# Will this change to a Trainium2 kernel pass its check?

The kernel runs 4 model parts in a row (aimv2, gmlpb, mamba370, rnnt) on the 8 cores of one Trainium2 chip. It is written with Tile and Bass and kept as a source tree under src/, which a build step joins into one file. The check builds it, runs it in the instruction-level simulator with the race detector on, and compares the outputs with a reference. The source before the change passes.

## The change

~~~diff
--- a/src/aimv2/mlp.py
+++ b/src/aimv2/mlp.py
@@ -45,6 +45,7 @@
         for _ in range(3):
             next(steps)
         env.background("rest", 2)
+        env.background("c", 1)
         next(steps)
         return self.y0T
     def project(self, half, banks):
--- a/src/aimv2/oproj.py
+++ b/src/aimv2/oproj.py
@@ -1,27 +1,32 @@
 from src.aimv2.config import D, DK, HEADS, PARTS
 from src.common.env import ACT, ALU
 from src.common.norms import rsqrt
-def oproj(env, part, w_o, got, xT, vec, banks, rms_bank):
+HALF = DK // 2
+def products(env, part, w_o, got, banks):
+    n, out = PARTS[part][0], []
+    for j in range(2):
+        ps = env.bank(banks[j], [128, HALF, n])
+        for d in range(HALF):
+            at = 128 * (HALF * j + d)
+            for k in range(HEADS):
+                env.nc.tensor.matmul(ps[:, d, :], w_o[:, k, at : at + 128], got[:, k, :], start=k == 0, stop=k == HEADS - 1)
+        out.append(ps)
+    return out
+def normed(env, part, products, xT, vec, bank):
     nc, n = env.nc, PARTS[part][0]
     x2, xg, sq, rs = (env.tile(f"{k}_{part}") for k in ("x2", "xg", "sq", "rs"))
     h2 = env.exchange.tiles["h2_ab"] if part == "ab" else env.tile("h2_c")
-    total, half = env.bank(rms_bank, [128, n]), DK // 2
-    for j in range(2):
-        ps, cut = env.bank(banks[j], [128, half, n]), slice(half * j, half * j + half)
-        for d in range(half):
-            at = 128 * (half * j + d)
-            for k in range(HEADS):
-                nc.tensor.matmul(ps[:, d, :], w_o[:, k, at : at + 128], got[:, k, :], start=k == 0, stop=k == HEADS - 1)
+    total, cuts = env.bank(bank, [128, n]), [slice(HALF * j, HALF * j + HALF) for j in range(2)]
+    for cut, ps in zip(cuts, products):
         nc.vector.tensor_tensor(out=x2[:, cut], in0=ps[:], in1=xT[:, cut], op=ALU.add)
         nc.scalar.activation(out=sq[:, cut], in_=x2[:, cut], func=ACT.Square)
-        for d in range(half * j, half * j + half):
+        for d in range(cut.start, cut.stop):
             nc.vector.tensor_scalar(out=xg[:, d, :], in0=x2[:, d, :], scalar1=vec.col("g_m", d), scalar2=None, op0=ALU.mult)
     for d in range(DK):
         nc.tensor.matmul(total[:], env.consts.ones[:], sq[:, d, :], start=d == 0, stop=d == DK - 1)
     rsqrt(env, rs[:], total[:], 1.0 / D)
     own = h2[:, 0] if part == "ab" else h2[:]
-    for j in range(2):
-        cut = slice(half * j, half * j + half)
-        nc.vector.tensor_tensor(out=own[:, cut], in0=xg[:, cut], in1=rs[:].unsqueeze(1).to_broadcast([128, half, n]), op=ALU.mult)
+    for cut in cuts:
+        nc.vector.tensor_tensor(out=own[:, cut], in0=xg[:, cut], in1=rs[:].unsqueeze(1).to_broadcast([128, HALF, n]), op=ALU.mult)
     return x2, h2
 
--- a/src/aimv2/stages.py
+++ b/src/aimv2/stages.py
@@ -4,7 +4,7 @@
 from src.aimv2.mlp import Mlp
 from src.aimv2.mlp_tp import MlpTp
 from src.aimv2.norm_in import NormIn, own_x, own_xT
-from src.aimv2.oproj import oproj
+from src.aimv2.oproj import normed, products
 from src.aimv2.qkv import Qkv
 from src.common.vectors import Vectors
 class Aimv2:
@@ -39,7 +39,7 @@
         self.vec.turn(4)
     def cross(self):
         env = self.env
-        self.x2, self.h2 = oproj(env, "ab", self.w_o, self.got, self.xT["ab"], self.vec, [0, 1], 2)
+        self.x2, self.h2 = normed(env, "ab", products(env, "ab", self.w_o, self.got, (0, 1)), self.xT["ab"], self.vec, 2)
         env.exchange.swap(self.h2[:, 1], self.h2[:, 0])
         env.background.add("c", in_background(env, self.qkv, self.mix["c"], (8, 9)))
         env.background.add("c", self.rest_of_c())
@@ -57,7 +57,9 @@
         env, got = self.env, self.env.exchange.tiles["got_c"]
         env.exchange.broadcast(got[:], self.mix["c"][:], rearrange="R p S k -> S p R k")
         yield
-        x2, h2 = oproj(env, "c", self.w_o, got, self.xT["c"], self.vec, [4, 5], 6)
+        ps = products(env, "c", self.w_o, got, (6, 7))
+        yield
+        x2, h2 = normed(env, "c", ps, self.xT["c"], self.vec, 4)
         yield
         yield from self.tp.run(x2, h2)
         for half in range(2):
--- a/src/gmlpb/stages.py
+++ b/src/gmlpb/stages.py
@@ -16,13 +16,13 @@
         h, tmp = env.tile("g_h"), [env.tile(f"g_ln_{n}") for n in ("c", "sq", "rs")]
         for _ in layer_norm(env, env.banks([0, 1]), h[:], env.y0T[:, :DK, :], tmp, DK, D):
             warm(env, 3, 2)
-        use(env, GELU)
         for k in range(DK):
             g, b = vec.col("g_a", k), vec.col("b_a", k)
             if k % 2:
                 nc.scalar.activation(out=h[:, k, :], in_=h[:, k, :], func=ACT.Identity, scale=g, bias=b)
             else:
                 nc.vector.tensor_scalar(out=h[:, k, :], in0=h[:, k, :], scalar1=g, scalar2=b, op0=ALU.mult, op1=ALU.add)
+        use(env, GELU)
         self.h = h
     def project(self, first_rows):
         env = self.env
@@ -31,7 +31,7 @@
         env.exchange.broadcast(self.side[:], nrm[:], rearrange="R p (S c) -> S p R c")
         self.u = env.tile("g_u")
         env.background("rest", 1)
-        gate_half(env, self.prm, self.h, self.u, 0, CT // 2, (3, 6, 7))
+        gate_half(env, self.prm, self.h, self.u, 0, CT // 2, (2, 3))
         first_rows()
         env.background("c", 2)
     def spatial(self):
--- a/src/schedule.py
+++ b/src/schedule.py
@@ -55,7 +55,7 @@
             gmlpb.spatial()
             gmlpb.prm.load_out()
             bg("c", 1)
-            warm(env, 10, 3)
+            warm(env, 16, 3)
             gmlpb.finish()
             mamba.enter()
             bg.finish("m")
~~~

## Review

The diff moves background steps, splits oproj into products and normed, and changes PSUM banks for part c from 4, 5, 6 to 6, 7, 4. The hunk in src/schedule.py touches one warm call. In what order do the stages, the background queues and the finish calls run around that hunk?

~~~text
$ cat -n src/schedule.py | sed -n '1,80p'
1	from concourse import mybir
2	from src.aimv2 import mlp_tp
3	from src.aimv2 import plan as aimv2_plan
4	from src.aimv2.emit import store
5	from src.aimv2.stages import Aimv2
6	from src.common import consts, vectors
7	from src.common.background import Background, warm
8	from src.common.env import Env
9	from src.common.exchange import Exchange
10	from src.common.pipeline import Pipeline
11	from src.common.sends import Outbox
12	from src.common.stream import Stream
13	from src.gmlpb import plan as gmlpb_plan
14	from src.gmlpb.stages import Gmlpb
15	from src.mamba370 import plan as mamba_plan
16	from src.mamba370.stages import Mamba
17	from src.rnnt import plan as rnnt_plan
18	from src.rnnt.stages import Rnnt
19	E = mybir.EngineType
20	STAGES = "start a_norm a_qkv a_att a_oproj a_mlp a_mlp2 g_in g_spat g_out m_in m_mix m_out r_in r_rec r_mlp end".split()
21	REMOTE = "got_ab got_c h2_ab part_got0 part_got1 g_side_all g_got m_h_all m_y1T_all m_got".split()
22	def run(tc, ins, outs):
23	    bufs = consts.BUFS | aimv2_plan.bufs() | gmlpb_plan.bufs() | mamba_plan.bufs() | rnnt_plan.bufs()
24	    with Env(tc, ins, outs, STAGES, bufs) as env:
25	        env.stream, env.background, env.pipeline = Stream(env), Background(), Pipeline(env)
26	        env.outbox = [Outbox(env, i) for i in range(4)]
27	        bg = env.background
28	        env.boxes = mlp_tp.boxes(env)
29	        env.exchange = Exchange(env, REMOTE, [o.box for o in env.outbox] + env.boxes, 20)
30	        with env.exchange.open(), tc.manual_schedule(engines={E.PE, E.Activation, E.DVE, E.SP}):
31	            vectors.clear_rows(env, ("aimv2", "gmlpb", "mamba", "rnnt", "long_row", "short_row", "tiny_row"))
32	            env.consts = consts.Consts(env)
33	            aimv2, gmlpb, mamba, rnnt = Aimv2(env), Gmlpb(env), Mamba(env), Rnnt(env)
34	            aimv2.attend(gmlpb.prm.load_early)
35	            gmlpb.prm.gains((5, 6, 7))
36	            warm(env, 5, 4)
37	            aimv2.cross()
38	            for layer in (mamba, rnnt):
39	                layer.prm.load_small()
40	            stores = list(gmlpb.prm.turn_pos(range(4), (4, 5, 6, 7)))
41	            for keep in stores + list(gmlpb.prm.turn_pos((4, 5), (4, 5))):
42	                keep()
43	            gmlpb.prm.vec.turn(6)
44	            warm(env, 8, 4)
45	            bg.add("rest", aimv2.rest())
46	            aimv2.feed_forward(gmlpb.prm.load_in)
47	            env.stream.hold(aimv2.mlp.last)
48	            mamba.prm.load()
49	            gmlpb.prm.sort_pos()
50	            gmlpb.norm()
51	            gmlpb.project(aimv2.first_rows)
52	            bg.add("m", mamba.prm.prepare())
53	            bg("m", 5)
54	            warm(env, 8, 2)
55	            gmlpb.spatial()
56	            gmlpb.prm.load_out()
57	            bg("c", 1)
58	            warm(env, 10, 3)
59	            gmlpb.finish()
60	            mamba.enter()
61	            bg.finish("m")
62	            bg("c", 8)
63	            mamba.scan()
64	            mamba.prm.load_out(0, 16)
65	            rnnt.prm.fetch("w_in", "w_back")
66	            for _ in mamba.prm.prepare_out(0, 16):
67	                pass
68	            bg("c", 8)
69	            mamba.finish()
70	            gmlpb.emit()
71	            bg.finish("rest")
72	            rnnt.prm.fetch("w_o", "w_mup", "w_mdown")
73	            bg.add("y2", mamba.rest())
74	            rnnt.recur()
75	            store(env, "ab", 0)
76	            env.outbox[1].store([lambda t: t[:, :]])
77	            rnnt.finish()
78	            env.outbox[2].store([lambda t: t[:, :]])
79	            for half in range(2):
80	                store(env, "c", half)
~~~

The order is cross, feed_forward, gmlpb.norm, gmlpb.project, spatial, then bg("c", 1), finish and two bg("c", 8), at lines 37 to 69. The diff splits the part-c generator in src/aimv2/stages.py with one more yield. Which steps does that generator hold?

~~~text
$ cat -n src/aimv2/stages.py | sed -n '1,80p'
1	from src.aimv2.attention import in_background, pipelined
2	from src.aimv2.config import PARTS
3	from src.aimv2.emit import rows, send
4	from src.aimv2.mlp import Mlp
5	from src.aimv2.mlp_tp import MlpTp
6	from src.aimv2.norm_in import NormIn, own_x, own_xT
7	from src.aimv2.oproj import oproj
8	from src.aimv2.qkv import Qkv
9	from src.common.vectors import Vectors
10	class Aimv2:
11	    def __init__(self, env):
12	        self.env, ins = env, env.ins
13	        self.vec = Vectors(env, "aimv2", [("g_m", ins["aimv2_g_m"], 128)])
14	        self.qkv, self.mlp, self.tp = Qkv(env), Mlp(env), MlpTp(env)
15	    def attend(self, load_pos):
16	        env, qkv = self.env, self.qkv
17	        norm = NormIn(env, qkv)
18	        norm.load([0, 1])
19	        qkv.load_gain()
20	        for key, tiles in (("k", (2, 3)), ("q", (4, 5)), ("v", (6, 7, 8, 9))):
21	            qkv.load(key)
22	            norm.load(tiles)
23	        env.load_pid()
24	        own = {"ab": own_x(env, "ab")}
25	        self.vec.load()
26	        self.mlp.load_up(0, 2)
27	        self.w_o, self.got, self.mix = env.tile("w_o"), env.exchange.tiles["got_ab"], {p: env.tile(f"mix_{p}") for p in PARTS}
28	        env.stream.weights(self.w_o, (self.w_o[:], env.ins["aimv2_w_o"].rearrange("(k p) d -> p k d", p=128)))
29	        own["c"] = own_x(env, "c")
30	        load_pos()
31	        self.mlp.load_up(2, 3)
32	        self.mlp.load_down(0)
33	        self.xT = {}
34	        norm.run(lambda: self.xT.update(ab=own_xT(env, "ab", own["ab"], 0)))
35	        for n in pipelined(env, qkv, [(self.mix["ab"], i) for i in range(6)] + [(self.mix["c"], i) for i in (6, 7)]):
36	            if n == 6:
37	                env.exchange.broadcast(self.got[:], self.mix["ab"][:], rearrange="R p S k -> S p R k")
38	        self.xT["c"] = own_xT(env, "c", own["c"], 3)
39	        self.vec.turn(4)
40	    def cross(self):
41	        env = self.env
42	        self.x2, self.h2 = oproj(env, "ab", self.w_o, self.got, self.xT["ab"], self.vec, [0, 1], 2)
43	        env.exchange.swap(self.h2[:, 1], self.h2[:, 0])
44	        env.background.add("c", in_background(env, self.qkv, self.mix["c"], (8, 9)))
45	        env.background.add("c", self.rest_of_c())
46	    def feed_forward(self, load):
47	        self.env.y0T = self.mlp.run(self.h2, self.x2, {0: (load, lambda: self.mlp.load_down(1)), 4: (self.tp.load,)})
48	    def first_rows(self):
49	        self.env.y0_rows = rows(self.env, "ab", self.env.y0T, 0, 3)
50	    def rest(self):
51	        env = self.env
52	        yield from self.mlp.project(1, (4, 5))
53	        send(env, "ab", env.y0_rows, 0)
54	        send(env, "ab", rows(env, "ab", env.y0T, 1, 7), 1)
55	        yield
56	    def rest_of_c(self):
57	        env, got = self.env, self.env.exchange.tiles["got_c"]
58	        env.exchange.broadcast(got[:], self.mix["c"][:], rearrange="R p S k -> S p R k")
59	        yield
60	        x2, h2 = oproj(env, "c", self.w_o, got, self.xT["c"], self.vec, [4, 5], 6)
61	        yield
62	        yield from self.tp.run(x2, h2)
63	        for half in range(2):
64	            send(env, "c", rows(env, "c", self.tp.y0T, half, 5), half)
65	            yield
~~~

The diff calls env.background("c", 1), warm(env, 16, 3), use and env.bank. The definitions of these names and their callers decide what runs when. Where in src/ are the background calls, in_background and warm, and where are the bank functions and use defined?

~~~text
$ grep -rnE 'background|bg\(|def (warm|bank|banks|use|tile|rsqrt)\b|warm\(' src
src/aimv2/stages.py:1:from src.aimv2.attention import in_background, pipelined
src/aimv2/stages.py:44:        env.background.add("c", in_background(env, self.qkv, self.mix["c"], (8, 9)))
src/aimv2/stages.py:45:        env.background.add("c", self.rest_of_c())
src/aimv2/norm_in.py:4:from src.common.background import warm
src/aimv2/norm_in.py:45:        warm(env, 5)
src/aimv2/norm_in.py:57:                warm(env, (5, 9, 3)[n])
src/aimv2/mlp.py:41:            env.background("c", 0 if m == 0 else 2 if m + 1 == HT else 1)
src/aimv2/mlp.py:47:        env.background("rest", 2)
src/aimv2/attention.py:73:def in_background(env, qkv, mix, tiles):
src/schedule.py:7:from src.common.background import Background, warm
src/schedule.py:25:        env.stream, env.background, env.pipeline = Stream(env), Background(), Pipeline(env)
src/schedule.py:27:        bg = env.background
src/schedule.py:36:            warm(env, 5, 4)
src/schedule.py:44:            warm(env, 8, 4)
src/schedule.py:53:            bg("m", 5)
src/schedule.py:54:            warm(env, 8, 2)
src/schedule.py:57:            bg("c", 1)
src/schedule.py:58:            warm(env, 10, 3)
src/schedule.py:62:            bg("c", 8)
src/schedule.py:68:            bg("c", 8)
src/common/arena.py:40:    def tile(self, name, shape=None):
src/common/arena.py:45:    def bank(self, i, shape, dtype=F32):
src/common/arena.py:51:    def tile(self, shape, dtype=F32):
src/common/tables.py:3:def use(env, name):
src/common/env.py:21:    def banks(self, banks):
src/common/background.py:16:def warm(env, n, bank=7):
src/common/norms.py:3:def rsqrt(env, out, in_, scale):
src/gmlpb/stages.py:1:from src.common.background import warm
src/gmlpb/stages.py:18:            warm(env, 3, 2)
src/gmlpb/stages.py:33:        env.background("rest", 1)
src/gmlpb/stages.py:36:        env.background("c", 2)
src/gmlpb/stages.py:43:        env.background("rest", 1)
src/mamba370/mix.py:62:            env.background("c", 2)
src/rnnt/recur.py:5:    nc, trail, bg = env.nc, env.tile("r_trail"), env.background
src/rnnt/recur.py:32:        bg("y2", 1)
src/rnnt/recur.py:33:        bg("c", 0 if i < 3 else 2 if i < 7 else 1)
src/rnnt/mlp.py:2:from src.common.background import warm
src/rnnt/mlp.py:8:    nc, col, banks, bg = env.nc, prm.vec.col, env.banks([0, 1, 2, 3]), env.background
src/rnnt/mlp.py:21:            warm(env, 4, 6)
src/rnnt/mlp.py:23:            warm(env, 5, 6)
~~~

rest_of_c (src/aimv2/stages.py:56-65) yields after the broadcast and again after oproj; the grep shows background steps in mlp.py:41 and 47, gmlpb/stages.py:33, 36 and 43, mix.py:62 and recur.py:33. How many "c" steps does the up-projection loop take, and which banks does the code after mlp.py:47 hold?

~~~text
$ cat -n src/aimv2/mlp.py | sed -n '1,70p'
1	from concourse import bass
2	from src.aimv2.config import DK, HT, LOADS
3	from src.common.env import ACT, ALU
4	from src.common.tables import EXP_TANH, LOG_EXP, use
5	N = 96
6	COLS = 128 * HT
7	def silu_times(env, out, tmp, gate, up):
8	    nc = env.nc
9	    nc.scalar.activation(out=tmp, in_=gate, func=ACT.Tanh, scale=0.5)
10	    nc.vector.scalar_tensor_tensor(out=tmp, in0=tmp, scalar=1.0, in1=gate, op0=ALU.add, op1=ALU.mult)
11	    nc.vector.scalar_tensor_tensor(out=out, in0=tmp, scalar=0.5, in1=up, op0=ALU.mult, op1=ALU.mult)
12	class Mlp:
13	    def __init__(self, env):
14	        self.env, self.w, self.down = env, [], {}
15	    def load_up(self, first, last):
16	        env, at = self.env, (self.env.pid % 2) * COLS
17	        src = [env.ins[f"aimv2_w_{n}"] for n in ("gate", "up")]
18	        for i in range(first, last):
19	            m0, n = LOADS[i]
20	            w = env.tile(f"w_gu{i}")
21	            env.stream.weights(w, *((w[:, j], src[j][:, bass.ds(at + 128 * m0, 128 * n)].rearrange("(k p) h -> p k h", p=128)) for j in range(2)))
22	            self.w += [(w, m) for m in range(n)]
23	    def load_down(self, half):
24	        w, at = self.env.tile(f"w_dn{half}"), (self.env.pid % 2) * COLS
25	        src = self.env.ins["aimv2_w_down"][bass.ds(at, COLS), 512 * half : 512 * half + 512]
26	        self.env.stream.weights(w, (w[:], src.rearrange("(h p) d -> p h d", p=128)))
27	        self.down[half] = w
28	    def run(self, h2, x2, loads):
29	        env, nc, banks = self.env, self.env.nc, self.env.banks([0, 1])
30	        self.hid, self.y0T, self.x2 = env.tile("hid_ab"), env.tile("y0T_ab"), x2
31	        use(env, EXP_TANH)
32	        for m, (w, i) in enumerate(self.w):
33	            ps = banks.tile([128, 2, 2, N])
34	            for j in range(2):
35	                for k in range(DK):
36	                    ins = nc.tensor.matmul(ps[:, j], w[:, j, k, 128 * i : 128 * i + 128], h2[:, :, k, :], start=k == 0, stop=k == DK - 1)
37	            if m == 0:
38	                env.stream.hold(ins)
39	            for load in loads.get(m, ()):
40	                load()
41	            env.background("c", 0 if m == 0 else 2 if m + 1 == HT else 1)
42	            silu_times(env, self.hid[:, m], env.tile("act_ab")[:], ps[:, 0], ps[:, 1])
43	        use(env, LOG_EXP)
44	        steps = self.project(0, (2, 3))
45	        for _ in range(3):
46	            next(steps)
47	        env.background("rest", 2)
48	        next(steps)
49	        return self.y0T
50	    def project(self, half, banks):
51	        env, nc = self.env, self.env.nc
52	        accs = [env.bank(b, [128, 2, 2, N]) for b in banks]
53	        for m in range(HT):
54	            for d in range(4):
55	                nc.tensor.matmul(accs[d // 2][:, d % 2], self.down[half][:, m, 128 * d : 128 * d + 128], self.hid[:, m], start=m == 0 and d % 2 == 0, stop=m == HT - 1 and d % 2 == 1)
56	            if m == HT // 2:
57	                yield
58	        yield
59	        mine, theirs, got = env.tile(f"part_own{half}"), env.tile(f"part_peer{half}"), env.exchange.tiles[f"part_got{half}"]
60	        for j, acc in enumerate(accs):
61	            cut = slice(2 * j, 2 * j + 2)
62	            (nc.scalar.copy if j else nc.vector.tensor_copy)(out=theirs[:, cut], in_=acc[:, :, 1])
63	        env.exchange.swap(got[:], theirs[:])
64	        for j, acc in enumerate(accs):
65	            cut, at = slice(2 * j, 2 * j + 2), 4 * half + 2 * j
66	            nc.vector.tensor_tensor(out=mine[:, cut], in0=acc[:, :, 0], in1=self.x2[:, at : at + 2], op=ALU.add)
67	        yield
68	        self.last = nc.vector.tensor_tensor(out=self.y0T[:, 4 * half : 4 * half + 4], in0=mine[:], in1=got[:], op=ALU.add)
69	        yield
~~~

Line 41 of src/aimv2/mlp.py gives 0 steps at m == 0, 2 at m + 1 == HT and 1 otherwise; after background("rest", 2) the generator from src/aimv2/stages.py:52 holds banks 4 and 5 with its sums complete at the yield of line 58. How many steps and which banks does in_background, first in queue "c", use?

~~~text
$ cat -n src/aimv2/attention.py | sed -n '20,92p'
20	    def top_of_row(self):
21	        self.env.nc.vector.tensor_reduce(out=self.bias, in_=self.s[:, :T], axis=AX.X, op=ALU.max, negate=True)
22	    def exp(self):
23	        self.p, self.pt = self.env.tile("att_p"), self.env.tile("att_pt")
24	        self.env.nc.scalar.activation(out=self.p[:], in_=self.s[:, :T], func=ACT.Exp, bias=self.bias, accum_out=self.total)
25	    def turn(self):
26	        nc, self.ps = self.env.nc, [self.env.bank(b, [128, 8, 128], BF16) for b in self.t_banks]
27	        for h, ps in enumerate(self.ps):
28	            for j in range(HALF):
29	                nc.tensor.transpose(out=ps[:, j, :], in_=self.p[:, 128 * (HALF * h + j) : 128 * (HALF * h + j + 1)], identity=self.env.consts.ident[:])
30	            nc.vector.tensor_copy(out=self.pt[:, HALF * h : HALF * h + HALF, :], in_=ps[:, :HALF, :])
31	    def values(self):
32	        nc = self.env.nc
33	        self.acc = self.ps[1][:, HALF : HALF + 2, :].rearrange("p a b -> p (a b)").bitcast(F32)
34	        for j in range(TILES):
35	            nc.tensor.matmul(self.acc, self.pt[:, j, :], self.qkv.v[:, j, :], start=j == 0, stop=j == TILES - 1)
36	    def inverse(self):
37	        self.env.nc.vector.reciprocal(out=self.inv, in_=self.total)
38	    def divide(self):
39	        self.o = self.env.tile("att_o")
40	        self.env.nc.scalar.activation(out=self.o[:], in_=self.acc, func=ACT.Copy, scale=self.inv)
41	    def turn_back(self, bank):
42	        self.back = bank[:, HALF + 2, :]
43	        self.env.nc.tensor.transpose(out=self.back, in_=self.o[:], identity=self.env.consts.ident[:])
44	    def emit(self):
45	        self.env.nc.scalar.copy(out=self.out, in_=self.back.rearrange("p (c n) -> p c n", c=self.out.shape[1]))
46	def pipelined(env, qkv, jobs):
47	    blocks = [Block(env, qkv, mix, i, 3 * (n % 2), (6, 7)) for n, (mix, i) in enumerate(jobs)]
48	    for b in blocks[:2]:
49	        b.scores()
50	        b.top_of_row()
51	    blocks[0].exp()
52	    qkv.values_left()
53	    blocks[1].exp()
54	    qkv.queries_left()
55	    for n, b in enumerate(blocks):
56	        if n and n + 1 < len(blocks):
57	            blocks[n + 1].exp()
58	        b.turn()
59	        b.inverse()
60	        if n:
61	            blocks[n - 1].turn_back(b.ps[0])
62	        if n + 2 < len(blocks):
63	            blocks[n + 2].scores()
64	            blocks[n + 2].top_of_row()
65	        b.values()
66	        if n:
67	            blocks[n - 1].emit()
68	        b.divide()
69	        yield n
70	    b.turn_back(b.ps[1])
71	    b.emit()
72	    yield n + 1
73	def in_background(env, qkv, mix, tiles):
74	    for i in tiles:
75	        b = Block(env, qkv, mix, i, 4, (7, 7))
76	        b.scores()
77	        b.top_of_row()
78	        yield
79	        b.exp()
80	        yield
81	        b.turn()
82	        yield
83	        b.values()
84	        b.inverse()
85	        b.divide()
86	        yield
87	        b.turn_back(b.ps[1])
88	        b.emit()
89	        yield
~~~

in_background has five yields for each of two tiles, so 10 steps; line 75 hands Block the bank numbers 4 and 7. The eleventh "c" step is the broadcast of stages.py:58; its place depends on HT, printed in no line yet. Where is LOADS set, and which lines of src/ name PSUM banks, of which 4, 6 and 7 may collide with the split oproj?

~~~text
$ grep -rnE '^(HT|LOADS|HALF|PARTS|DK|CT)\b|import .*\bHT\b|env\.banks?\(|bank=|\(env, banks|gains\(|sort_pos|turn_pos|\.turn\(' src
src/aimv2/stages.py:39:        self.vec.turn(4)
src/aimv2/config.py:8:PARTS = {"ab": (A + B, range(0, 6)), "c": (C, range(6, 10))}
src/aimv2/config.py:10:LOADS = [(0, 4), (4, 4), (8, 3)]
src/aimv2/norm_in.py:12:        self.env, self.qkv, self.banks = env, qkv, env.banks([0, 1])
src/aimv2/norm_in.py:51:            self.turn()
src/aimv2/norm_in.py:72:    ps = env.bank(bank, [128, DK, rows], BF16)
src/aimv2/mlp.py:2:from src.aimv2.config import DK, HT, LOADS
src/aimv2/mlp.py:29:        env, nc, banks = self.env, self.env.nc, self.env.banks([0, 1])
src/aimv2/mlp.py:52:        accs = [env.bank(b, [128, 2, 2, N]) for b in banks]
src/aimv2/mlp_tp.py:29:            ps = [env.bank(b, [128, CORES, C]) for b in (4, 5)]
src/aimv2/mlp_tp.py:37:        banks, part = env.banks([4, 5]), env.tile("part_c")
src/aimv2/mlp_tp.py:48:        ps = env.bank(4, [128, DK, C])
src/aimv2/plan.py:1:from src.aimv2.config import DK, E, HEADS, HT, LOADS, PARTS, T, TILES
src/aimv2/attention.py:5:HALF = TILES // 2
src/aimv2/attention.py:16:        self.s, st = env.bank(self.s_bank, [128, 1536]), env.tile("att_s")
src/aimv2/attention.py:26:        nc, self.ps = self.env.nc, [self.env.bank(b, [128, 8, 128], BF16) for b in self.t_banks]
src/aimv2/attention.py:58:        b.turn()
src/aimv2/attention.py:81:        b.turn()
src/aimv2/qkv.py:8:        self.banks = env.banks([2, 3, 4, 5])
src/aimv2/qkv.py:29:        nc, ps = self.env.nc, self.env.bank(bank, [128, 4, E])
src/aimv2/qkv.py:47:        self.banks = self.env.banks([7, 6])
src/aimv2/emit.py:6:    ps, y = env.bank(bank, [n, 4, 128], BF16), env.tile(f"y0_{part}{half}")
src/aimv2/oproj.py:8:    total, half = env.bank(rms_bank, [128, n]), DK // 2
src/aimv2/oproj.py:10:        ps, cut = env.bank(banks[j], [128, half, n]), slice(half * j, half * j + half)
src/schedule.py:35:            gmlpb.prm.gains((5, 6, 7))
src/schedule.py:40:            stores = list(gmlpb.prm.turn_pos(range(4), (4, 5, 6, 7)))
src/schedule.py:41:            for keep in stores + list(gmlpb.prm.turn_pos((4, 5), (4, 5))):
src/schedule.py:43:            gmlpb.prm.vec.turn(6)
src/schedule.py:49:            gmlpb.prm.sort_pos()
src/common/rows.py:5:    ps = env.bank(bank, [p, n])
src/common/vectors.py:21:        ps = self.env.bank(bank, [128, 128], BF16)
src/common/background.py:16:def warm(env, n, bank=7):
src/common/background.py:17:    ps = env.bank(bank, [128, 512])
src/common/norms.py:17:def layer_norm(env, banks, out, x, tmp, nk, size):
src/common/norms.py:26:    rms_scale(env, banks.tile([128, shape[2]])[:], sq[:], rs[:], c[:], nk, size)
src/gmlpb/params.py:30:    def turn_pos(self, tiles, banks):
src/gmlpb/params.py:33:            ps = env.bank(bank, [128, T], BF16)
src/gmlpb/params.py:37:    def sort_pos(self):
src/gmlpb/params.py:44:    def gains(self, banks):
src/gmlpb/stages.py:17:        for _ in layer_norm(env, env.banks([0, 1]), h[:], env.y0T[:, :DK, :], tmp, DK, D):
(68 lines in all)
~~~

LOADS in config.py:10 holds 4, 4 and 3 tiles, hence 11 values of m; the loop spends 0 + 9 + 2 = 11 steps, ending at the got_c broadcast, and the new step likely runs products on banks 6 and 7. The diff cuts the banks of gate_half from three to (2, 3). How does gate_half, used in src/gmlpb/stages.py, consume its bank list?

~~~text
$ cat -n src/gmlpb/project.py | sed -n '1,50p'
1	from src.common.env import ACT, ALU
2	from src.common.norms import rsqrt_small
3	from src.common.rows import add_row
4	from src.gmlpb.config import CT, DK, HALF, N, P
5	def side_half(env, prm, h):
6	    nc = env.nc
7	    side, st, mv, rs, nrm = (env.tile(f"g_{n}") for n in ("side", "st", "mv", "rs", "nrm"))
8	    for j in range(3):
9	        ps, cut = env.bank(j, [N, 512]), slice(512 * j, 512 * j + 512)
10	        add_row(env, ps[:], prm.rows, cut, start=True, stop=False)
11	        for k in range(DK):
12	            nc.tensor.matmul(ps[:], h[:, k, :], prm.w_in[:, 1, k, cut], start=False, stop=k == DK - 1)
13	        nc.scalar.activation(out=side[:, cut], in_=ps[:], func=ACT.Gelu_apprx_tanh)
14	        nc.vector.bn_stats(out=st[:, j, :], in_=side[:, cut])
15	    nc.vector.bn_aggr(out=mv[:], in_=st[:])
16	    rsqrt_small(env, rs[:], mv[:, 1:2], 1.0)
17	    nc.vector.tensor_scalar(out=nrm[:], in0=side[:], scalar1=mv[:, 0:1], scalar2=rs[:], op0=ALU.subtract, op1=ALU.mult)
18	    for j, op in ((0, ALU.mult), (1, ALU.add)):
19	        nc.vector.tensor_tensor(out=nrm[:], in0=nrm[:], in1=prm.gain[:, j, :], op=op)
20	    return nrm
21	def gate_half(env, prm, h, u, first, last, banks):
22	    nc = env.nc
23	    def product(c):
24	        def run(ps):
25	            for k in range(DK):
26	                ins = nc.tensor.matmul(ps[:], prm.w_in[:, 0, k, P * c : P * c + P], h[:, k, :], start=k == 0, stop=k == DK - 1)
27	            return ins
28	        return run
29	    def copy(c):
30	        return lambda eng, ps: eng.activation(out=u[:, c, :], in_=ps[:], func=ACT.Gelu_apprx_tanh, bias=prm.vec.col("b_in", c, P))
31	    tiles = [env.bank(b, [P, N]) for b in banks]
32	    env.pipeline.run("gate", tiles, [("act", product(c), copy(c)) for c in range(first, last)], [h, u, prm.w_in, prm.vec.cols])
~~~

gate_half takes one bank tile per name and passes the list to env.pipeline.run at line 32, while side_half holds banks 0, 1 and 2 (line 9). Whether two tiles suffice depends on that class, imported in src/schedule.py:10. How does it size its counts and slots?

~~~text
$ cat -n src/common/pipeline.py | sed -n '1,80p'
1	class Pipeline:
2	    def __init__(self, env):
3	        tc, nc = env.tc, env.nc
4	        self.env, self.made = env, tc.alloc_semaphore("made")
5	        self.engines = {"act": nc.scalar, "dve": nc.vector}
6	        self.out = {name: tc.alloc_semaphore(f"out_{name}") for name in self.engines}
7	    def run(self, name, tiles, jobs, sbuf):
8	        pe, count, freed, done = self.env.nc.tensor, dict.fromkeys(self.engines, 0), {}, {}
9	        with self.env.tc.tile_critical(name=name, done=done):
10	            for i, (eng, product, copy) in enumerate(jobs):
11	                slot = i % len(tiles)
12	                if slot in freed:
13	                    pe.wait_ge(*freed[slot])
14	                product(tiles[slot]).then_inc(self.made, 1)
15	                self.engines[eng].wait_ge(self.made, i + 1)
16	                copy(self.engines[eng], tiles[slot]).then_inc(self.out[eng], 1)
17	                count[eng] += 1
18	                freed[slot] = (self.out[eng], count[eng])
19	            for eng, n in count.items():
20	                if n:
21	                    done[self.out[eng], n] = [*tiles, *sbuf]
22	            done[self.made, len(jobs)] = [*tiles, *sbuf]
~~~

Each slot is guarded by pe.wait_ge on the count of its own copy (lines 11 to 18), which works for any tile count, and the closing counts follow the jobs, not the tiles. The bank tiles come through env.bank, grep-listed in src/common/arena.py:45. How are banks placed and reused?

~~~text
$ cat -n src/common/arena.py | sed -n '1,80p'
1	from dataclasses import dataclass
2	from math import prod
3	from concourse import mybir
4	BF16, F32 = mybir.dt.bfloat16, mybir.dt.float32
5	LIMIT, BANK = 208 * 1024, 2048
6	@dataclass
7	class Buf:
8	    shape: list
9	    dtype: object
10	    born: str
11	    dies: str
12	    slots: int = 1
13	    @property
14	    def bytes(self):
15	        size = prod(self.shape[1:]) * (2 if self.dtype == BF16 else 4)
16	        return (size + 31) // 32 * 32 * self.slots
17	def first_fit(bufs, stages, key):
18	    at, done = {}, []
19	    for name, b in sorted(bufs.items(), key=key):
20	        lo, hi = stages.index(b.born), stages.index(b.dies)
21	        assert lo <= hi, name
22	        off = 0
23	        for o, size, l, h in sorted(done):
24	            if l <= hi and lo <= h and o < off + b.bytes and off < o + size:
25	                off = o + size
26	        at[name] = off
27	        done.append((off, b.bytes, lo, hi))
28	    return max(o + s for o, s, _, _ in done), at
29	def place(bufs, stages):
30	    span = lambda b: stages.index(b.dies) - stages.index(b.born) + 1
31	    keys = [lambda kv: (-kv[1].bytes, kv[0]), lambda kv: (-kv[1].bytes * span(kv[1]), kv[0]), lambda kv: (-span(kv[1]), -kv[1].bytes, kv[0])]
32	    keys += [lambda kv: (kv[1].bytes < 4096, -span(kv[1]), -kv[1].bytes, kv[0]), lambda kv: (kv[1].bytes < 8192, stages.index(kv[1].born), -kv[1].bytes, kv[0])]
33	    top, at = min((first_fit(bufs, stages, k) for k in keys), key=lambda r: r[0])
34	    assert top <= LIMIT, f"SBUF plan needs {top} of {LIMIT} bytes"
35	    return at
36	class Arena:
37	    def __init__(self, env, stages, bufs):
38	        self.bufs, self.at, self.count = bufs, place(bufs, stages), {}
39	        self.sbuf, self.psum = env.pool("arena"), env.psum_pool("banks")
40	    def tile(self, name, shape=None):
41	        b, n = self.bufs[name], self.count.get(name, 0)
42	        self.count[name] = n + 1
43	        off = self.at[name] + b.bytes // b.slots * (n % b.slots)
44	        return self.sbuf.tile(list(shape or b.shape), b.dtype, offset=off, name=f"{name}_{n}")
45	    def bank(self, i, shape, dtype=F32):
46	        n = self.count[i] = self.count.get(i, 0) + 1
47	        return self.psum.tile(list(shape), dtype, offset=BANK * i, name=f"bank{i}_{n}")
48	class Banks:
49	    def __init__(self, arena, banks):
50	        self.arena, self.banks, self.n = arena, list(banks), 0
51	    def tile(self, shape, dtype=F32):
52	        self.n += 1
53	        return self.arena.bank(self.banks[(self.n - 1) % len(self.banks)], shape, dtype)
~~~

A bank tile sits at 2048 times its number (arena.py:45-47), with no second slot, so the products in 6 and 7 must stay untouched until normed reads them. The earlier grep was cut before mamba370 and the rest of gmlpb. Does mamba.prm.load, sort_pos or another call between mlp.py:48 and the background step of gmlpb/stages.py:36 take bank 6 or 7, and what sets the moved GELU table?

~~~text
$ grep -rnE 'def (load|sort_pos|prepare|use)\(|\.bank\(|env\.banks\(|(GELU|LOG_EXP|EXP_TANH)\b.*=|(GELU|EXP)\)|[Tt]able_' src
src/aimv2/norm_in.py:12:        self.env, self.qkv, self.banks = env, qkv, env.banks([0, 1])
src/aimv2/norm_in.py:14:    def load(self, tiles):
src/aimv2/norm_in.py:44:        use(env, LOG_EXP)
src/aimv2/norm_in.py:72:    ps = env.bank(bank, [128, DK, rows], BF16)
src/aimv2/mlp.py:29:        env, nc, banks = self.env, self.env.nc, self.env.banks([0, 1])
src/aimv2/mlp.py:43:        use(env, LOG_EXP)
src/aimv2/mlp.py:52:        accs = [env.bank(b, [128, 2, 2, N]) for b in banks]
src/aimv2/mlp_tp.py:12:    def load(self):
src/aimv2/mlp_tp.py:29:            ps = [env.bank(b, [128, CORES, C]) for b in (4, 5)]
src/aimv2/mlp_tp.py:37:        banks, part = env.banks([4, 5]), env.tile("part_c")
src/aimv2/mlp_tp.py:48:        ps = env.bank(4, [128, DK, C])
src/aimv2/attention.py:16:        self.s, st = env.bank(self.s_bank, [128, 1536]), env.tile("att_s")
src/aimv2/attention.py:26:        nc, self.ps = self.env.nc, [self.env.bank(b, [128, 8, 128], BF16) for b in self.t_banks]
src/aimv2/qkv.py:8:        self.banks = env.banks([2, 3, 4, 5])
src/aimv2/qkv.py:9:    def load(self, key):
src/aimv2/qkv.py:29:        nc, ps = self.env.nc, self.env.bank(bank, [128, 4, E])
src/aimv2/qkv.py:47:        self.banks = self.env.banks([7, 6])
src/aimv2/emit.py:6:    ps, y = env.bank(bank, [n, 4, 128], BF16), env.tile(f"y0_{part}{half}")
src/aimv2/oproj.py:8:    total, half = env.bank(rms_bank, [128, n]), DK // 2
src/aimv2/oproj.py:10:        ps, cut = env.bank(banks[j], [128, half, n]), slice(half * j, half * j + half)
src/common/arena.py:53:        return self.arena.bank(self.banks[(self.n - 1) % len(self.banks)], shape, dtype)
src/common/stream.py:8:    def load(self, dst, src):
src/common/tables.py:1:LOG_EXP, EXP_TANH = "natural_log_exp_and_others", "exp_and_others"
src/common/tables.py:2:GELU, SILU, SIGMOID = "gelu_apprx_tanh_and_others", "silu_and_others", "sigmoid_and_others"
src/common/tables.py:3:def use(env, name):
src/common/tables.py:6:        env.nc.scalar.preload_act_table_set(name)
src/common/rows.py:5:    ps = env.bank(bank, [p, n])
src/common/vectors.py:16:    def load(self):
src/common/vectors.py:21:        ps = self.env.bank(bank, [128, 128], BF16)
src/common/background.py:17:    ps = env.bank(bank, [128, 512])
src/common/norms.py:4:    use(env, LOG_EXP)
src/gmlpb/params.py:33:            ps = env.bank(bank, [128, T], BF16)
src/gmlpb/params.py:37:    def sort_pos(self):
src/gmlpb/stages.py:17:        for _ in layer_norm(env, env.banks([0, 1]), h[:], env.y0T[:, :DK, :], tmp, DK, D):
src/gmlpb/stages.py:19:        use(env, GELU)
src/gmlpb/project.py:9:        ps, cut = env.bank(j, [N, 512]), slice(512 * j, 512 * j + 512)
src/gmlpb/project.py:31:    tiles = [env.bank(b, [P, N]) for b in banks]
src/gmlpb/out.py:5:    nc, y1, prod, ps = env.nc, env.tile("y1"), env.tile("g_prod"), env.bank(0, [N, D])
src/gmlpb/spatial.py:6:    accs = [(h, s0, n, at, env.bank(2 * h + j, [P, CORES, n])) for h in range(2) for j, (s0, n, at) in enumerate(((0, A, 0), (B0, B, A)))]
src/mamba370/params.py:25:    def load(self):
(63 lines in all)
~~~

Of the users of banks shown, 6 and 7 appear between mlp.py:48 and gmlpb/stages.py:36 in none; the list was cut short of its 63 lines, so mamba.prm.load is known only as params.py:25. The gate now lends bank 2 and 3 to env.pipeline.run inside tile_critical (pipeline.py:9). Where do the docs say how a critical section waits for earlier users of such tiles?

~~~text
$ grep -rnE 'tile_critical|critical.*(wait|depend|engine|semaphore|clear|done)' docs
(library or docs, not printed)
~~~

The products of part c now stand on the PE queue right after mlp.py:47, one step after the got_c broadcast of stages.py:58, and before the gmlpb work. The exchange object built at src/schedule.py:29 decides whether that wait can be met. Who increments and who waits for broadcast and swap, and with which counts?

~~~text
$ cat -n src/common/exchange.py | sed -n '1,80p'
1	from contextlib import contextmanager
2	from concourse import mybir
3	from concourse.replica_groups import get_cc_xor_peer_info
4	from src.common.tokens import CORES
5	GROUP = [list(range(CORES))]
6	ARMS = 128
7	POOL = mybir.EngineType.Pool
8	class Exchange:
9	    def __init__(self, env, tiles, boxes, sems):
10	        self.env, self.n, self.sems = env, 0, sems
11	        self.tiles = {n: env.tile(n) for n in tiles}
12	        self.outs = [t[:] for t in self.tiles.values()] + [b[:] for b in boxes]
13	    @contextmanager
14	    def open(self):
15	        with self.env.tc.collective(replica_groups=GROUP, shared_outs=self.outs, sems=self.sems) as self.cc:
16	            yield
17	    def sem(self):
18	        self.n += 1
19	        return self.cc.sems[self.n - 1]
20	    def broadcast(self, dst, src, **pattern):
21	        sem = self.sem()
22	        inc = self.cc.remote_dma_broadcast_einops(dst, src, remote_sem=sem, **pattern)
23	        self.cc.wait_inc(sem, inc, acquire=[dst])
24	    def swap(self, dst, src):
25	        sem = self.sem()
26	        for arm in self.env.tc.SwitchCoreId([POOL], n=ARMS):
27	            self.point(arm.logical, 1, dst, src, sem)
28	        self.cc.wait_inc(sem, get_cc_xor_peer_info(0, 1).peer_dma_mask.bit_count(), acquire=[dst])
29	    def point(self, core, xor, dst, src, sem):
30	        peer = get_cc_xor_peer_info(core, xor)
31	        self.cc.remote_dma(dst, src, remote_sem=sem, pid=peer.peer_pid, routing_id=peer.peer_routing_id, dma_engine_mask=peer.peer_dma_mask)
~~~

Each sem of broadcast and swap is taken once from cc.sems (exchange.py:17-31), with its own wait_inc, and the change adds none. The docs grep pointed to 02-tile.md:118-140; those lines were not read, so the entry stays open. Does the changed kernel pass?

## Verdict

1. The change runs one "c" step after mlp.py:47. LOADS gives 4 + 4 + 3 = 11 values of m, so line 41 spends 0 + 9 + 2 = 11 steps: 10 from in_background (two tiles, five yields each) and the got_c broadcast. The new step is therefore products; the two steps at gmlpb/stages.py:36 become normed and the first of tp.run, formerly oproj and the same tp.run step.
2. Banks 6 and 7: the background attention ends both uses (4 to 6 for scores, 7 for transposes) by step 10. Until normed, printed users take 0 to 3: layer_norm, warm, side_half, gate_half now in (2, 3), rows in 3. The unread mamba.prm.load is open, likely only DMA.
3. Bank 4: rest's sums are copied in the step before gate_half (mlp.py:60-66), before normed asks for bank 4. mlp_tp takes 4 and 5 later.
4. Two gate slots: pipeline.py:12-18 waits per slot, and the closing counts follow the jobs. Entry waits on bank 2 and 3 were not read; open, likely kept by Tile.
5. Deadlock: PE waits earlier for got_c, but its broadcast is issued beforehand and each transfer has its own semaphore (exchange.py:17-31). The Pool queue's order was not read; the weightiest open risk, likely harmless.
6. The table: rsqrt calls use(LOG_EXP) in norms.py:4; Identity likely works under it.

Forecast: passes.

## The check

~~~text
tile_stack_aimv2_gmlpb_mamba370_rnnt.py: 50 modules, 1723 lines
Relative error of output 0 in the simulator: 3.546e-03
Relative error of output 1 in the simulator: 5.654e-03
Relative error of output 2 in the simulator: 7.380e-03
Relative error of output 3 in the simulator: 8.677e-03
1 passed
~~~

## What the pass rests on

The changed kernel passes; all four relative errors are below 1e-2. Its safety likely rests most on gate_half keeping off banks 6 and 7, since the unread products lie there from mlp.py:48 to normed. When does a tile of a pool with offset= release its slot, and what becomes of a read traced after an overlapping tile was requested?

~~~text
$ grep -rnE 'offset=|release.*(last|overlap|older)|overlap.*(tile|releas)|waiting for tile slot' docs/trainium-docs/programming-models/02-tile.md
(library or docs, not printed)
~~~

The docs page 02-tile.md says at line 48 that tiles placed with offset= may overlap, and that Tile holds back the first write to a tile until the last use of every tile that was written before it on the same bytes. A gate on banks 6 and 7 would then wait for the later normed. In src/aimv2/emit.py, does rows, which first_rows runs between them, tie DVE to a PE transpose behind the gate?

~~~text
$ cat -n src/aimv2/emit.py | sed -n '1,25p'
1	from src.aimv2.config import PARTS
2	from src.common.arena import BF16
3	from src.common.tokens import A, B, B0, C, C0, CORES
4	def rows(env, part, y0T, half, bank):
5	    nc, n = env.nc, PARTS[part][0]
6	    ps, y = env.bank(bank, [n, 4, 128], BF16), env.tile(f"y0_{part}{half}")
7	    for k in range(4):
8	        nc.tensor.transpose(out=ps[:, k, :], in_=y0T[:, 4 * half + k, :], identity=env.consts.ident[:])
9	    nc.vector.tensor_copy(out=y[:], in_=ps[:].rearrange("p k d -> p (k d)"))
10	    return y
11	def send(env, part, y, half):
12	    cols = slice(512 * half, 512 * half + 512)
13	    parts = [(y[at : at + n, :], lambda out, r, n=n, base=base: out[base + n * r : base + n * r + n, cols]) for at, n, base in {"ab": ((0, A, 0), (A, B, B0)), "c": ((0, C, C0),)}[part]]
14	    env.outbox[0].send(parts)
15	def store(env, part, half):
16	    lo, hi = {"ab": (0, C0), "c": (C0, C0 + CORES * C)}[part]
17	    env.outbox[0].store([lambda t: t[lo:hi, 512 * half : 512 * half + 512]])
~~~

rows runs in first_rows, and the generator queue decides where normed stands. In src/common/background.py, does a call such as env.background("c", 2) run the steps at once, in trace order after gate_half, so that the reads of the products follow the gate?

~~~text
$ cat -n src/common/background.py | sed -n '1,30p'
1	class Background:
2	    def __init__(self):
3	        self.chains = {}
4	    def add(self, name, gen):
5	        self.chains.setdefault(name, []).append(gen)
6	    def __call__(self, name, n=1):
7	        chain = self.chains.get(name, [])
8	        while n and chain:
9	            try:
10	                next(chain[0])
11	                n -= 1
12	            except StopIteration:
13	                chain.pop(0)
14	    def finish(self, name):
15	        self(name, 10**6)
16	def warm(env, n, bank=7):
17	    ps = env.bank(bank, [128, 512])
18	    for i in range(n):
19	        env.nc.tensor.matmul(ps[:], env.consts.ident[:], env.consts.tri[:], start=i == 0, stop=i == n - 1)
~~~

rows has a DVE copy of PE transposes (emit.py:8-9), and Background runs its steps at once, so normed is traced after gate_half and first_rows. How does the build or the run end when gate_half again borrows banks 6 and 7 while the products of part c lie there unread?

The bank list (2, 3) keeps gate_half off banks 6 and 7, where products writes before gmlpb.project and which normed reads on DVE only after gate_half and first_rows. With (3, 6, 7), the gate's first PE write to bank 6 must wait for the last use of the product tile, the DVE add. On DVE that add stands behind the copy of rows (emit.py:9), which waits for PE transposes traced after the gate. With PE and DVE kept in traced order, this closes a cycle of waits, so Tile's scheduler should report a deadlock at the build.

~~~diff
--- a/src/gmlpb/stages.py
+++ b/src/gmlpb/stages.py
@@ -31,7 +31,7 @@
         env.exchange.broadcast(self.side[:], nrm[:], rearrange="R p (S c) -> S p R c")
         self.u = env.tile("g_u")
         env.background("rest", 1)
-        gate_half(env, self.prm, self.h, self.u, 0, CT // 2, (2, 3))
+        gate_half(env, self.prm, self.h, self.u, 0, CT // 2, (3, 6, 7))
         first_rows()
         env.background("c", 2)
     def spatial(self):
~~~

Deadlock: the build should end in Tile's scheduler with a message on a tile slot or release of a bank 6 or bank 7 tile, with the gate section waiting; the 8 cores should never run.

~~~text
tile_stack_aimv2_gmlpb_mamba370_rnnt.py: 50 modules, 1723 lines
E   concourse.bass_interp.DeadlockException: Deadlock detected!
E   Tile bank6_17_2216 (needed by I-5998, InstRemoteWaitInc from src/common/pipeline.py:9) is waiting for a slot of tag 'offset=12288 bytes=2048 bufs=1 align_bytes=32' of pool 'banks' (bufs=1); all of that tag's slots are held by bank6_16_1920.
E   Tile m_u_0_2609 (needed by I-2612, InstMemset from src/mamba370/project.py:9) is waiting for a slot of tag 'offset=89120 bytes=4128 bufs=1 align_bytes=32' of pool 'arena' (bufs=1); live tiles on the bytes of that tag's free slots: g_h_0_2009.
E   If the tiles on a line above must be live at the same time, raise bufs= for their tag or give some of them another tag.
E   If tiles on the same bytes must be live at the same time, give one of them other bytes, for example with offset= or a larger ring window.
Core 0 deadlocked waiting for tile slot bank6_17_2216 (space=PSUM, bytes=262144, tag=Some("offset=12288 bytes=2048 bufs=1 align_bytes=32_banks_98")) in I-5998
Core 0 deadlocked waiting for tile slot m_u_0_2609 (space=SB, bytes=528384, tag=Some("offset=89120 bytes=4128 bufs=1 align_bytes=32_arena_95")) in I-2612
(cores stuck: [0]; every core's waits and its program are in check.log)
1 failed
~~~

## Why

In the changed src/aimv2/stages.py, products writes part c to banks 6 and 7 in the background step after src/aimv2/mlp.py:47, and normed reads them on DVE in a step traced after gate_half and first_rows. With that gate_half on banks 2 and 3 the kernel passed. With only (3, 6, 7) restored, Tile's scheduler deadlocked at the build: bank6_17_2216, needed at src/common/pipeline.py:9, waited for the slot held by bank6_16_1920. The message does not print the rest of the cycle; the DVE copy at src/aimv2/emit.py:9 is likely its link. The runs do not isolate the GELU table, bank 4 or the got_c order. In these runs, the gate held while its banks carried no products awaiting a later-traced read, and failed when they did.

Read before the verdict: src/schedule.py:1-80, src/aimv2/stages.py:1-80, src/aimv2/mlp.py:1-70, src/aimv2/attention.py:20-92, src/gmlpb/project.py:1-50, src/common/pipeline.py:1-80, src/common/arena.py:1-80, src/common/exchange.py:1-80.
